# Will this change to a Trainium2 kernel pass its check?

The kernel runs 3 model parts in a row (fnetl, yuan, dsdec) on the 8 cores of one Trainium2 chip. It is written with Tile and Bass and kept as a source tree under src/, which a build step joins into one file. The check builds it, runs it in the instruction-level simulator with the race detector on, and compares the outputs with a reference. The source before the change passes.

## The change

~~~diff
--- a/src/dsdec/stage_attend.py
+++ b/src/dsdec/stage_attend.py
@@ -77,12 +77,12 @@
 def run(kit):
     nc, a, pe, act, dve = kit.nc, kit.arena, kit.pe, kit.act, kit.dve
     with kit.section("dsdec_attend") as s:
-        kit.warm(s, 4, 4)
+        kit.warm(s, 4, 1)
         got = a["GQ"][:, :, 0:30].rearrange("p r (k h) -> p k r h", h=2)
         queries = a["QP"][:, :, :, 0:16].rearrange("p k b (r h) -> p (k b) r h", h=2)
         placed = dve.tick(nc.vector.tensor_copy(queries, got))
         row = new_token.latent_row(kit, 5)
-        kit.stream.feed(16.5, after=(pe, pe.n))
+        kit.stream.feed(until="WU3", after=(pe, pe.n))
         dve.hold(nc.tensor, placed)
         counts = [scores(kit, 0)]
         turned = new_token.turned(kit, row, 7, 3)
--- a/src/dsdec/stage_ffn.py
+++ b/src/dsdec/stage_ffn.py
@@ -8,7 +8,8 @@
     with kit.section("dsdec_ffn") as s:
         ident, total = a["CB"][:, :128], a.bank(0, KD * B)
         nc.tensor.matmul(total, ident, a["X3T"][:], start=True, stop=False)
-        kit.warm(s, 5, 2)
+        kit.warm(s, 5, 4)
+        kit.stream.feed(until="WD3", after=(pe, pe.n))
         dve.tick(zero_tail(nc.vector, a["HID3"]))
         for r in range(8):
             ins = nc.tensor.matmul(total, ident, a["GO"][:, r, :], start=False, stop=r == 7)
@@ -20,7 +21,7 @@
         dve.chain()
         dve.hold(nc.tensor, small_norm.run(kit, a["X4"][:], "dsdec_g_m", a.bank(7, B), squared=squared))
         nc.scalar.preload_act_table(ACTF.Silu)
-        kit.stream.feed(until="WD3", after=(pe, pe.n))
+        pe.hold(nc.sync)
         gate, up = (a.bank(bank, len(FT) * B).rearrange("p (m t) -> p m t", m=len(FT)) for bank in (1, 2))
         for m, (first, count) in enumerate(FT):
             up_from = 64 if count <= 64 else 0
--- a/src/schedule.py
+++ b/src/schedule.py
@@ -51,7 +51,7 @@
     yuan_ffn.run(kit)
     last_rows = [gather(a["P24"][:, part].rearrange("p m t -> p (m t)"), a[f"GX{part}"][:]) for part in range(2)]
     rows = [scatter(a[f"OUT{part}"][:], a[f"IN{part}"][:]) for part in range(2)]
-    send(last_rows[0], rows[0], last_rows[1], rows[1])
+    send(*last_rows, *rows)
 def dsdec(kit):
     nc, a, send = kit.nc, kit.arena, kit.exchange.send
     stage_cache.prepare_weights(kit)
@@ -60,16 +60,14 @@
     stage_enter.run(kit)
     stage_queries.run(kit)
     send(scatter(a["QS"][:], a["GQ"][:]))
+    stage_finish.run(kit)
     stage_attend.run(kit)
     send(scatter(a["CS"][:], a["GC"][:]))
     stage_out.run(kit)
-    send(gather(flat(a["OS"]), a["GO"][:]))
-    stage_finish.run(kit)
+    y1 = nc.dram_tensor("y1_rows", [320, 2048], mybir.dt.bfloat16)
+    send(gather(flat(a["OS"]), a["GO"][:]), to_root(a["Y1R"][:40, :], y1[:, :], lambda r: y1[40 * r : 40 * r + 40, :]))
     dsdec_ffn.run(kit)
-    y1 = nc.dram_tensor("y1_rows", [320, 2048], mybir.dt.bfloat16)
-    rows = to_root(a["Y1R"][:40, :], y1[:, :], lambda r: y1[40 * r : 40 * r + 40, :])
-    last = [to_root(flat(a[f"FS{part}"]), a[f"IN{part}"][:], lambda r, part=part: a[f"IN{part}"][:, r, 0:192]) for part in range(2)]
-    send(rows, *last)
+    send(*(to_root(flat(a[f"FS{part}"]), a[f"IN{part}"][:], lambda r, part=part: a[f"IN{part}"][:, r, 0:192]) for part in range(2)))
     store(kit, kit.outs[1][:, :], y1[:, :])
     dsdec_finish.run(kit)
     for part in range(2):
--- a/src/yuan/stage_finish.py
+++ b/src/yuan/stage_finish.py
@@ -8,8 +8,6 @@
         for part in range(2):
             m = slice(KZ * part, KZ * part + KZ)
             full = fold.receive(kit, s, part, part, first=True)
-            if part == 1:
-                kit.stream.feed(until="WU3", after=(pe, full))
             pe.hold(nc.vector, full)
             bank = a.bank(part, 320).rearrange("p (m t) -> p m t", m=KZ)
             n = dve.tick(nc.vector.tensor_tensor(a["Y1T"][:, m, :], bank, a["X2"][:, m, :], ADD))
~~~

## Review

The diff moves stage_finish.run ahead of stage_attend.run and regroups sends in src/schedule.py. In what order do the stages, sends and stores stand in src/schedule.py before the change?

~~~text
$ cat -n src/schedule.py | sed -n '1,80p'
1	from concourse import mybir
2	from src.common.exchange import gather, scatter, to_root
3	from src.common.kit import Kit
4	from src.dsdec import config as dsdec_config
5	from src.dsdec import loads as dsdec_loads
6	from src.dsdec import stage_attend, stage_cache, stage_enter, stage_out, stage_queries
7	from src.dsdec import stage_ffn as dsdec_ffn
8	from src.dsdec import stage_finish as dsdec_finish
9	from src.fnetl import config as fnetl_config
10	from src.fnetl import loads as fnetl_loads
11	from src.fnetl import stage_ffn, stage_norm, stage_rows
12	from src.yuan import config as yuan_config
13	from src.yuan import loads as yuan_loads
14	from src.yuan import prepare, stage_attention, stage_finish
15	from src.yuan import stage_ffn as yuan_ffn
16	from src.yuan import stage_norm as yuan_norm
17	def spec():
18	    return {**fnetl_config.SPEC, **yuan_config.SPEC, **dsdec_config.SPEC}
19	def flat(t):
20	    return t[:].rearrange("p m t -> p (m t)")
21	def run(tc, ins, outs):
22	    kit = Kit(tc, ins, outs)
23	    kit.stream.plan(fnetl_loads.plan(kit), yuan_loads.plan(kit), dsdec_loads.plan(kit))
24	    fnetl(kit)
25	    yuan(kit)
26	    dsdec(kit)
27	    assert not kit.stream.pending, kit.stream.pending[0].key
28	def gather_halves(kit, name):
29	    kit.exchange.send(*(gather(flat(kit.arena[f"{name}{part}"]), kit.arena[f"IN{part}"][:]) for part in range(2)))
30	def scatter_parts(kit):
31	    kit.exchange.send(*(scatter(kit.arena[f"OUT{part}"][:], kit.arena[f"IN{part}"][:]) for part in range(2)))
32	def store(kit, out, rows):
33	    for _ in kit.exchange.on_root([mybir.EngineType.SP]):
34	        kit.nc.sync.dma_start(out, rows, max_dma_last_dim=2048)
35	def fnetl(kit):
36	    stage_rows.run(kit, kit.nc.scalar.partition_id())
37	    gather_halves(kit, "X1B")
38	    stage_ffn.run(kit)
39	    scatter_parts(kit)
40	    stage_norm.run(kit)
41	def yuan(kit):
42	    a, send = kit.arena, kit.exchange.send
43	    send(gather(flat(a["ZN"]), a["GZ"][:]), to_root(a["Y0R"][:80, :], a["Y0G"][:], lambda r: a["Y0G"][:, r, :]))
44	    prepare.turn_angles(kit, 0)
45	    prepare.zero_short_block(kit)
46	    stage_attention.run(kit)
47	    store(kit, kit.outs[0][:, :].rearrange("(r p) f -> p r f", r=8), a["Y0G"][:])
48	    scatter_parts(kit)
49	    yuan_norm.run(kit)
50	    gather_halves(kit, "H2T")
51	    yuan_ffn.run(kit)
52	    last_rows = [gather(a["P24"][:, part].rearrange("p m t -> p (m t)"), a[f"GX{part}"][:]) for part in range(2)]
53	    rows = [scatter(a[f"OUT{part}"][:], a[f"IN{part}"][:]) for part in range(2)]
54	    send(last_rows[0], rows[0], last_rows[1], rows[1])
55	def dsdec(kit):
56	    nc, a, send = kit.nc, kit.arena, kit.exchange.send
57	    stage_cache.prepare_weights(kit)
58	    stage_cache.turn_sequence(kit, 1)
59	    stage_cache.turn_sequence(kit, 2)
60	    stage_enter.run(kit)
61	    stage_queries.run(kit)
62	    send(scatter(a["QS"][:], a["GQ"][:]))
63	    stage_attend.run(kit)
64	    send(scatter(a["CS"][:], a["GC"][:]))
65	    stage_out.run(kit)
66	    send(gather(flat(a["OS"]), a["GO"][:]))
67	    stage_finish.run(kit)
68	    dsdec_ffn.run(kit)
69	    y1 = nc.dram_tensor("y1_rows", [320, 2048], mybir.dt.bfloat16)
70	    rows = to_root(a["Y1R"][:40, :], y1[:, :], lambda r: y1[40 * r : 40 * r + 40, :])
71	    last = [to_root(flat(a[f"FS{part}"]), a[f"IN{part}"][:], lambda r, part=part: a[f"IN{part}"][:, r, 0:192]) for part in range(2)]
72	    send(rows, *last)
73	    store(kit, kit.outs[1][:, :], y1[:, :])
74	    dsdec_finish.run(kit)
75	    for part in range(2):
76	        cols = slice(1024 * part, 1024 * part + 1024)
77	        nc.sync.dma_start(kit.outs[2][:, cols], a[f"Y2R{part}"][:24, :])
~~~

The order is enter, queries, send QS, attend, send CS, out, send OS, finish, ffn, then one send with y1 rows and FS parts. Which semaphores and counts does src/common/exchange.py use for send and for each arrival?

~~~text
$ cat -n src/common/exchange.py | sed -n '1,80p'
1	from typing import NamedTuple
2	from concourse import mybir
3	from concourse.libnrt import PhysicalAddress, get_dma_mask_from_physical, logical_to_physical_core_id
4	CORES = [list(range(8))]
5	ARMS = 128
6	class Part(NamedTuple):
7	    src: object
8	    dst: object
9	    form: dict
10	    slot: object = None
11	def gather(src, dst):
12	    return Part(src, dst, dict(repeat="R p f -> S p R f"))
13	def scatter(src, dst):
14	    return Part(src, dst, dict(rearrange="R p S f -> S p R f"))
15	def to_root(src, dst, slot):
16	    return Part(src, dst, {}, slot)
17	class Exchange:
18	    def __init__(self, tc):
19	        self.tc = tc
20	    def send(self, *parts):
21	        outs = [part.dst for part in parts]
22	        with self.tc.collective(replica_groups=CORES, shared_outs=outs, sems=len(outs)) as cc:
23	            waits = []
24	            for part, arrived in zip(parts, cc.sems):
25	                if part.slot:
26	                    self._to_root(cc, arrived, part)
27	                else:
28	                    waits.append((part, arrived, cc.remote_dma_broadcast_einops(part.dst, part.src, remote_sem=arrived, **part.form)))
29	            for part, arrived, step in waits:
30	                cc.wait_inc(arrived, step, acquire=[part.dst])
31	        self.tc.no_sync_barrier()
32	    def _to_root(self, cc, arrived, part):
33	        for arm in self.tc.SwitchCoreId([mybir.EngineType.Pool], n=ARMS):
34	            rank, root = place_of(arm)
35	            engines = get_dma_mask_from_physical(int(arm), root.phys)
36	            cc.remote_dma(part.slot(rank), part.src, remote_sem=arrived, pid=root.pnc, routing_id=root.rid, dma_engine_mask=engines)
37	            if rank == 0:
38	                cc.wait_inc(arrived, sum(masks_to_root(arm)), acquire=[part.dst])
39	    def on_root(self, engines):
40	        for arm in self.tc.SwitchCoreId(engines, n=ARMS):
41	            if place_of(arm)[0] == 0:
42	                yield arm
43	def place_of(arm):
44	    rank = arm.logical % 8
45	    return rank, PhysicalAddress.from_phys(logical_to_physical_core_id(arm.logical - rank, arm.node_id_4))
46	def masks_to_root(arm):
47	    cores = [logical_to_physical_core_id(arm.logical + r, arm.node_id_4) for r in range(8)]
48	    return [get_dma_mask_from_physical(core, int(arm)).bit_count() for core in cores]
~~~

Exchange.send gives every part its own semaphore, issues the parts in order, and calls wait_inc in line 30 for broadcast parts, after all parts are issued, and in line 38, in the root's arm, for each root part. What do section and warm of src/common/kit.py do, and where do its lines and its stream object come from?

~~~text
$ cat -n src/common/kit.py | sed -n '1,80p'
1	from src.common.arena import Arena
2	from src.common.exchange import Exchange
3	from src.common.lines import Line
4	from src.common.section import Section
5	from src.common.stream import Stream
6	class Kit:
7	    def __init__(self, tc, ins, outs):
8	        self.tc, self.nc, self.ins, self.outs = tc, tc.nc, ins, outs
9	        nc = tc.nc
10	        self.pe = Line(tc, nc.tensor, "pe")
11	        self.act = Line(tc, nc.scalar, "act")
12	        self.dve = Line(tc, nc.vector, "dve")
13	        self.pool = Line(tc, nc.gpsimd, "pool")
14	        self.lines = (self.pe, self.act, self.dve, self.pool)
15	        self.arena = Arena(nc)
16	        self.stream = Stream(tc)
17	        self.exchange = Exchange(tc)
18	    def section(self, name):
19	        return Section(self, name)
20	    def warm(self, s, bank, microseconds):
21	        nc, zero = self.nc, self.arena["ZERO"]
22	        for _ in range(round(microseconds / 0.11)):
23	            ins = nc.tensor.matmul(self.arena.bank(bank, 256), zero[:, :128], zero[:], start=True, stop=True)
24	        self.pe.tick(ins)
25	        s.ends(self.pe, zero)
~~~

Which tiles does src/dsdec/stage_ffn.py touch around the moved feed to WD3, and what does pe count there?

~~~text
$ cat -n src/dsdec/stage_ffn.py | sed -n '1,80p'
1	from concourse import mybir
2	from src.common.layout import cols, zero_tail
3	from src.dsdec import small_norm
4	from src.dsdec.config import B, FT, KD
5	ACTF, MULT = mybir.ActivationFunctionType, mybir.AluOpType.mult
6	def run(kit):
7	    nc, a, pe, act, dve = kit.nc, kit.arena, kit.pe, kit.act, kit.dve
8	    with kit.section("dsdec_ffn") as s:
9	        ident, total = a["CB"][:, :128], a.bank(0, KD * B)
10	        nc.tensor.matmul(total, ident, a["X3T"][:], start=True, stop=False)
11	        kit.warm(s, 5, 2)
12	        dve.tick(zero_tail(nc.vector, a["HID3"]))
13	        for r in range(8):
14	            ins = nc.tensor.matmul(total, ident, a["GO"][:, r, :], start=False, stop=r == 7)
15	        x4 = total.rearrange("p (m t) -> p m t", m=KD)
16	        pe.hold(nc.scalar, pe.tick(ins))
17	        squared = act.tick(nc.scalar.activation(a["SQ3"][:], x4, ACTF.Square))
18	        act.hold(nc.vector, squared)
19	        dve.tick(nc.vector.tensor_copy(a["X4"][:], x4))
20	        dve.chain()
21	        dve.hold(nc.tensor, small_norm.run(kit, a["X4"][:], "dsdec_g_m", a.bank(7, B), squared=squared))
22	        nc.scalar.preload_act_table(ACTF.Silu)
23	        kit.stream.feed(until="WD3", after=(pe, pe.n))
24	        gate, up = (a.bank(bank, len(FT) * B).rearrange("p (m t) -> p m t", m=len(FT)) for bank in (1, 2))
25	        for m, (first, count) in enumerate(FT):
26	            up_from = 64 if count <= 64 else 0
27	            outs = (gate[:count, m, :], "WG3"), (up[up_from : up_from + count, m, :], "WU3")
28	            for k in range(KD):
29	                for out, name in outs:
30	                    ins = nc.tensor.matmul(out, a[name][:, k, first : first + count], a["H3T"][:, k, :], start=k == 0, stop=k == KD - 1)
31	        full = pe.tick(ins)
32	        pe.hold(nc.scalar, full)
33	        pe.hold(nc.vector, full)
34	        dve.chain()
35	        tail = FT[5][1]
36	        parts = ((128, 0, slice(0, 5)), (tail, 64, slice(5, 6)))
37	        for rows, up_from, m in parts:
38	            gated = act.tick(nc.scalar.activation(a["SG3"][:rows, m, :], gate[:rows, m, :], ACTF.Silu))
39	            act.hold(nc.vector, gated)
40	            factor = up[up_from : up_from + rows, m, :]
41	            made = dve.tick(nc.vector.tensor_tensor(a["HID3"][:rows, m, :], a["SG3"][:rows, m, :], factor, MULT))
42	        s.ends(pe, a["H3T"])
43	        dve.hold(nc.tensor, made)
44	        kit.stream.hold(nc.tensor, "WD3")
45	        for part in range(2):
46	            out = a.bank(3 + part, KD // 2 * B).rearrange("p (m t) -> p m t", m=KD // 2)
47	            for m in range(KD // 2):
48	                for k in range(len(FT)):
49	                    w = a["WDN"][:, k, cols(KD // 2 * part + m)]
50	                    ins = nc.tensor.matmul(out[:, m, :], w, a["HID3"][:, k, :], start=k == 0, stop=k == len(FT) - 1)
51	            line, engine = (act, nc.scalar) if part else (dve, nc.vector)
52	            copy = nc.scalar.copy if part else nc.vector.tensor_copy
53	            pe.hold(engine, pe.tick(ins))
54	            line.tick(copy(a[f"FS{part}"][:], out))
55	            s.ends(line, a[f"FS{part}"])
56	        s.last()
57	        s.ends(pe, *a.get("X3T", "GO", "CB", "SQ3", "ONES_B", "WG3", "WU3", "HID3", "WDN"))
58	        s.ends(act, *a.get("SQ3", "LNR", "EPS", "SG3"))
59	        s.ends(dve, *a.get("X4", "HT3", "H3T", "LNR", "VECB", "SG3", "HID3"))
60	        s.ends_all(pe, act, dve)
~~~

The read of src/dsdec/stage_ffn.py showed matmuls on WG3 and WU3 at line 30 with no stream hold in that file for them; its one stream hold is line 44 for WD3. How do Stream.feed with until and after, and Stream.hold, work in src/common/stream.py?

~~~text
$ cat -n src/common/stream.py | sed -n '1,50p'
1	from collections import namedtuple
2	RING = 12
3	Load = namedtuple("Load", "key target dst src")
4	Ticket = namedtuple("Ticket", "section sem value")
5	def kilobytes(load):
6	    return load.dst.free_nbytes() / 1024
7	class Stream:
8	    def __init__(self, tc):
9	        self.nc = tc.nc
10	        self.sems = [tc.alloc_semaphore(f"stream_{i}") for i in range(RING)]
11	        self.counts = [0] * RING
12	        self.turn = 0
13	        self.section = None
14	        self.pending, self.tickets = [], {}
15	        self.side, self.side_count = tc.alloc_semaphore("stream_side"), 0
16	    def enter(self, section):
17	        self.section, self.counts, self.side_count = section, [0] * RING, 0
18	    def plan(self, *lists):
19	        for loads in lists:
20	            self.pending += loads
21	    def feed(self, size=None, *, until=None, after=None):
22	        if after:
23	            after[0].hold(self.nc.sync, after[1])
24	        if until:
25	            size = sum(map(kilobytes, self.pending[: 1 + max(i for i, x in enumerate(self.pending) if x.key == until)]))
26	        while self.pending and size >= kilobytes(self.pending[0]) - 0.01:
27	            load = self.pending.pop(0)
28	            size -= kilobytes(load)
29	            self.start(load)
30	    def aside(self, engine, loads):
31	        for load in loads:
32	            engine.dma_start(load.dst, load.src).then_inc(self.side, 16)
33	        self.side_count += 16 * len(loads)
34	        for load in loads:
35	            self.section.at(self.side, self.side_count, (load.target,))
36	            self.tickets[load.key] = [Ticket(self.section, self.side, self.side_count)]
37	    def start(self, load):
38	        engine = self.nc.sync
39	        i = self.turn % RING
40	        self.turn += 1
41	        if self.counts[i]:
42	            engine.wait_ge(self.sems[i], self.counts[i])
43	        engine.dma_start(load.dst, load.src).then_inc(self.sems[i], 16)
44	        self.counts[i] += 16
45	        self.section.at(self.sems[i], self.counts[i], (load.target,))
46	        self.tickets.setdefault(load.key, []).append(Ticket(self.section, self.sems[i], self.counts[i]))
47	    def hold(self, engine, *keys):
48	        for ticket in (t for key in keys for t in self.tickets[key]):
49	            if ticket.section is self.section:
50	                engine.wait_ge(ticket.sem, ticket.value)
~~~

Stream.feed takes loads from the head of pending up to the last with the until key, with the wait of after= on sync ahead of them and, by line 42, a wait for each load whose ring semaphore already counts in the section; Stream.hold waits only for tickets of the current section, by line 49. In what order and with which targets does src/dsdec/loads.py list its loads, WU3 and WD3 among them?

~~~text
$ cat -n src/dsdec/loads.py | sed -n '1,30p'
1	from src.common import layout
2	from src.common.stream import Load
3	from src.dsdec.config import HID, KC, MINE, TILES
4	def cache(kit):
5	    a, ins, out = kit.arena, kit.ins, []
6	    for b in range(MINE):
7	        whole = ins["dsdec_lat_past"][b].rearrange("(p t) c -> p t c", t=TILES)
8	        out += [Load("LAT", a["LAT"], a["LAT"][:, b, t : t + 4], whole[:, t : t + 4]) for t in (0, 4)]
9	    rot = ins["dsdec_rot_past"][:, :, :].rearrange("b (p t) c -> p b t c", t=TILES)
10	    return out + [Load("ROT", a["ROT"], a["ROT"][:], rot)]
11	def angles(kit):
12	    t, out = kit.arena["TURN3"], []
13	    for c, name in enumerate(("dsdec_cos", "dsdec_sin")):
14	        out += [Load("TURN3", t, t[32 * h : 32 * h + 32, c : c + 1], kit.ins[name][:, :].rearrange("o e -> e o")) for h in range(2)]
15	    return out
16	def latent(kit, place, name):
17	    return Load(place, kit.arena[place], kit.arena[place][:], kit.ins[name][:, :, :].rearrange("(k p) h e -> p k (h e)", k=KC))
18	def plan(kit):
19	    a, ins, out = kit.arena, kit.ins, angles(kit) + cache(kit)
20	    out += [latent(kit, "WUK", "dsdec_w_uk"), latent(kit, "WUV", "dsdec_w_uv")]
21	    out += layout.load(kit, "WQ3", "dsdec_w_q") + layout.load(kit, "WKV", "dsdec_w_kv")
22	    out.append(Load("GCR", a["GCR"], a["GCR"][:, :], ins["dsdec_g_c"][:].unsqueeze(0).to_broadcast([3, 512])))
23	    src = ins["dsdec_w_o"]
24	    out += [Load("WO3", a["WO3"], a["WO3"][:, h, :], src[128 * h : 128 * h + 128, :]) for h in range(2)]
25	    gate, up = layout.load(kit, "WG3", "dsdec_w_gate", 4), layout.load(kit, "WU3", "dsdec_w_up", 4)
26	    for pair in zip(gate, up):
27	        out += pair
28	    wd, src = a["WDN"], ins["dsdec_w_down"]
29	    out += [Load("WD3", wd, wd[:, k, :], src[128 * k : 128 * k + 128, :]) for k in range(5)]
30	    return out + [Load("WD3", wd, wd[: HID - 640, 5, :], src[640:HID, :])]
~~~

src/dsdec/loads.py lists WG3 and WU3 in pairs at lines 25 to 27 and WD3 into tile WDN at lines 28 to 30. The hazards are per-section semaphore counts and loads in another section. How do sections begin, end and reset counts in src/common/section.py?

~~~text
$ cat -n src/common/section.py | sed -n '1,32p'
1	class Section:
2	    def __init__(self, kit, name):
3	        self.kit, self.done = kit, {}
4	        self.guard = kit.tc.tile_critical(name=name, done=self.done)
5	    def __enter__(self):
6	        for line in self.kit.lines:
7	            line.n = 0
8	        self.kit.arena.touched.clear()
9	        self.kit.arena.used.clear()
10	        self.kit.stream.enter(self)
11	        self.guard.__enter__()
12	        return self
13	    def ends(self, line, *tensors):
14	        self.at(line.sem, line.n, tensors)
15	    def ends_all(self, *lines):
16	        for line in lines:
17	            self.ends(line, *(self.kit.arena.banks[i] for i in sorted(self.kit.arena.touched)))
18	    def at(self, sem, value, tensors):
19	        self.done.setdefault((sem, value), []).extend(t[:] for t in tensors)
20	    def last(self):
21	        for line in self.kit.lines:
22	            if line.n:
23	                line.chain()
24	                line.tick(line.engine.nop())
25	                self.at(line.sem, line.n, ())
26	    def __exit__(self, *exc):
27	        listed = {t.name for tensors in self.done.values() for t in tensors}
28	        missing = {name for name in self.kit.arena.used if self.kit.arena.placed[name].name not in listed}
29	        assert exc[0] or not missing, f"done= leaves out {sorted(missing)}: the section would drain"
30	        for line in self.kit.lines:
31	            assert exc[0] or not line.n or (line.sem, line.n) in self.done, "last() is missing"
32	        return self.guard.__exit__(*exc)
~~~

src/common/section.py resets every line's n, clears the arena's records of use, and hands Tile a done map of semaphore value to tensors; arena tiles used in the section and left out raise at line 29. What do tick, hold and chain of a line do in src/common/lines.py, and what is the default count of hold?

~~~text
$ cat -n src/common/lines.py | sed -n '1,13p'
1	class Line:
2	    def __init__(self, tc, engine, name):
3	        self.engine = engine
4	        self.sem = tc.alloc_semaphore(f"line_{name}")
5	        self.n = 0
6	    def tick(self, instruction):
7	        instruction.then_inc(self.sem, 1)
8	        self.n += 1
9	        return self.n
10	    def hold(self, engine, count=None):
11	        engine.wait_ge(self.sem, self.n if count is None else count)
12	    def chain(self):
13	        self.engine.wait_ge(self.sem, self.n)
~~~

src/common/lines.py makes hold a bare wait_ge on the line's semaphore, so the changed dsdec/stage_ffn.py puts a last wait on sync with no load behind it there. Which lines of docs/ describe done of tile_critical, its semaphores' reset and the waits of the engines in it?

~~~text
$ grep -rnE 'done=|done entr|no wait on it|last value|back to zero|reset.*semaphore|semaphore.*reset' docs
(library or docs, not printed)
~~~

The grep pointed to docs/trainium-docs/programming-models/02-tile.md lines 118 to 175 on critical sections with done. What do these lines demand of waits, of values counted from the section's entry, and of semaphores shared by sections?

~~~text
$ cat -n docs/trainium-docs/programming-models/02-tile.md | sed -n '116,178p'
(library or docs, not printed)
~~~

By line 157 of that page Tile carries a listed semaphore's count from section to section and holds an increment back until the section before has reached its count; by line 153 later code that depends on what a body does with a listed tile is held for the tile's value. The grouping of sends remains: which lines of lib/concourse/tile.py speak of a collective's sems, shared_outs and wait_inc?

~~~text
$ grep -rnE 'wait_inc|shared_outs|local_sem|sems=' lib/concourse/tile.py
(library or docs, not printed)
~~~

The grep showed wait_inc at line 727 of lib/concourse/tile.py. The y1 arrival is now announced on the root inside a Switch arm ahead of a later collective: what do lines 727 to 800 of lib/concourse/tile.py say of wait_inc in arms and the next ready signal?

~~~text
$ cat -n lib/concourse/tile.py | sed -n '727,800p'
(library or docs, not printed)
~~~

By lines 756 to 760 of lib/concourse/tile.py totals on a slot may differ between arms, and the join brings the other arms up to the largest. Likely the changed kernel passes; the unseen point is the detector's rule.

## Verdict

1. The change runs stage_finish before attend, sends y1 with OS, feeds what is left up to WU3 in attend and WD3 early in ffn, and reorders yuan's last send.
2. Loads: they go to listed tiles, and Tile makes body instructions wait for earlier users (02-tile.md 153). WU3 was still pending after attend's old feed. Stream.hold for WD3 stays in the same section as its loads.
3. Counts: listed semaphores keep counting and increments wait for the previous section (157), so sync's trailing wait in ffn is met by PE's earlier ticks. The detector's own rule was not seen.
4. Sends: each part has its own slot; in the OS send both transfers stand ahead of the wait_inc calls. The join brings the other arms up to the largest total (tile.py 756-760), so y1 announced in the root's arm alone is likely no obstacle. The y1 store waits through acquire.
5. The risk that weighs most is the root wait ahead of a later collective; it is taken as closed.

Forecast: passes.

## The check

~~~text
tile_stack_fnetl_yuan_dsdec.py: 41 modules, 1777 lines
Relative error of output 0 in the simulator: 2.731e-03
Relative error of output 1 in the simulator: 6.265e-03
Relative error of output 2 in the simulator: 7.225e-03
1 passed
~~~

## What the pass rests on

The check passed, with relative errors of 2.731e-03, 6.265e-03 and 7.225e-03. The last WU3 load now starts in stage_attend, and WU3 is read two stages later by the matmul printed at dsdec/stage_ffn.py line 30, without a hold there. Into how many loads, with which key and target, does src/common/layout.py split WU3?

~~~text
$ cat -n src/common/layout.py | sed -n '1,12p'
1	from src.common.stream import Load
2	def cols(block):
3	    return slice(128 * block, 128 * block + 128)
4	def load(kit, place, name, pieces=1):
5	    a, src = kit.arena[place], kit.ins[name]
6	    blocks = src.shape[0] // 128
7	    whole, step = src[:, :].rearrange("(k p) f -> p k f", k=blocks), blocks // pieces
8	    return [Load(place, a, a[:, i : i + step, :], whole[:, i : i + step, :]) for i in range(0, blocks, step)]
9	def zero_tail(engine, t):
10	    last = t.shape[1] - 1
11	    engine.memset(t[32:64, last, :], 0.0)
12	    return engine.memset(t[64:128, last, :], 0.0)
~~~

src/common/layout.py line 8 splits WU3 into 4 loads, each with key WU3 and the whole tile as target, and src/common/stream.py line 45 lists the tile at each load's value. What does the check print when the last of these 4 loads keeps its semaphore value in done but no longer names the tile there?

The change loads the last WU3 piece in stage_attend, and dsdec/stage_ffn.py reads it in a later section with no stream hold. What makes PE wait for it is likely the done entry of src/common/stream.py line 45. Without the tile under the last load's value, Tile takes WU3 as finished when the earlier pieces are. The bytes should arrive well before the matmul, so the values should stay right, but no order binds the last DMA to PE, and the race detector should report it.

~~~diff
--- a/src/common/stream.py
+++ b/src/common/stream.py
@@ -42,7 +42,8 @@
             engine.wait_ge(self.sems[i], self.counts[i])
         engine.dma_start(load.dst, load.src).then_inc(self.sems[i], 16)
         self.counts[i] += 16
-        self.section.at(self.sems[i], self.counts[i], (load.target,))
+        last = load.key == "WU3" and all(x.key != "WU3" for x in self.pending)
+        self.section.at(self.sems[i], self.counts[i], () if last else (load.target,))
         self.tickets.setdefault(load.key, []).append(Ticket(self.section, self.sems[i], self.counts[i]))
     def hold(self, engine, *keys):
         for ticket in (t for key in keys for t in self.tickets[key]):
~~~

The race detector likely raises RaceCondition, a data race, on WU3, between the last WU3 load on the sync queue and a matmul of PE in dsdec/stage_ffn.py; the build should not refuse it.

~~~text
tile_stack_fnetl_yuan_dsdec.py: 41 modules, 1778 lines
E   concourse.bass_interp.WorkerRaceCondition: Worker process crashed during simulation: 1 (exit code 1), 2 (exit code 1), 3 (exit code 1), 4 (exit code 1), 5 (exit code 1), 6 (exit code 1), 7 (exit code 1), 8 (exit code 1)
E   Worker 1 raised bass_rust.RaceCondition: Single-core race (core 0)
E   READ(timed_kernel/WU3_118) without proper synchronization with prior op WRITE(timed_kernel/WU3_118) that updates stream_11 to 96, but this READ only waited on stream_11 >= 80. The prior op is SDMA packets on HWDGE queue of SP (qSPDynamicHW) engines 0,1,2,3,4,5,6,7,8,9,10,11,12,13,14,15 (#72 on engine 0).
E   Prior Instruction I-2893 :  SP DMACopy wait:S[stream_11]>=80 out=[dt.bfloat16@timed_kernel/WU3_118_set+8208:[[10944, 128], [684, 4], [1, 684]]] in=[dt.bfloat16@dsdec_w_up_set+1050624:[[684, 128], [87552, 4], [1, 684]]] queue=qSPDynamicHW mode=Copy oob_is_err=True cce_op=AluOpType.bypass single_packet=False ant_dge_precooked=True  update:S[stream_11]+=16 layer=timed_kernel
E   Current Instruction I-3379 :  PE Matmult out=[dt.float32@bank2_set:[[512, 128], [1, 24]]] in=[dt.bfloat16@timed_kernel/H3T_2650_set+288:[[384, 128], [1, 24]], dt.bfloat16@timed_kernel/WU3_118_set+8208:[[10944, 128], [1, 128]]] start_tensor_calc=False stop_tensor_calc=False tile_size=(128, 128) tile_position=(0, 0)  layer=timed_kernel
E   Prior WRITE AP: PhysicalAccessPattern(ap=[[10944, 128], [684, 4], [1, 684]], offset=8208, dtype=dt.bfloat16, dynamic_ap_info=None, memref='timed_kernel/WU3_118', memsetref='timed_kernel/WU3_118_set', shape_register=None, bass_ap=None)
E   Current READ AP: PhysicalAccessPattern(ap=[[10944, 128], [1, 128]], offset=8208, dtype=dt.bfloat16, dynamic_ap_info=None, memref='timed_kernel/WU3_118', memsetref='timed_kernel/WU3_118_set', shape_register=None, bass_ap=None)
E   Shadow view of prior WRITE:1883
E   Shadow view of current READ:2020
E   Prior Instruction Traceback:
E     File "test_sim_stack_fnetl_yuan_dsdec.py", line 1161, in test_tile_stack_fnetl_yuan_dsdec
E       _rtest()
E     File "test_sim_stack_fnetl_yuan_dsdec.py", line 867, in test_tile_stack_fnetl_yuan_dsdec
E       _ret = tile_stack_fnetl_yuan_dsdec_kernel(tc, ins, outs)
E     File "src/main.py:5, in tile_stack_fnetl_yuan_dsdec_kernel
E       schedule__run(tc, ins, outs)
E     File "src/schedule.py:26, in schedule__run
E       schedule__dsdec(kit)
E     File "src/schedule.py:64, in schedule__dsdec
E       dsdec_stage_attend__run(kit)
E     File "src/dsdec/stage_attend.py:85, in dsdec_stage_attend__run
E       kit.stream.feed(until="WU3", after=(pe, pe.n))
E     File "src/common/stream.py:29, in feed
E       self.start(load)
E     File "src/common/stream.py:43, in start
E       engine.dma_start(load.dst, load.src).then_inc(self.sems[i], 16)
E   Current Instruction Traceback:
E     File "test_sim_stack_fnetl_yuan_dsdec.py", line 1161, in test_tile_stack_fnetl_yuan_dsdec
E       _rtest()
E     File "test_sim_stack_fnetl_yuan_dsdec.py", line 867, in test_tile_stack_fnetl_yuan_dsdec
E       _ret = tile_stack_fnetl_yuan_dsdec_kernel(tc, ins, outs)
E     File "src/main.py:5, in tile_stack_fnetl_yuan_dsdec_kernel
E       schedule__run(tc, ins, outs)
E     File "src/schedule.py:26, in schedule__run
E       schedule__dsdec(kit)
E     File "src/schedule.py:69, in schedule__dsdec
E       dsdec_stage_ffn__run(kit)
E     File "src/dsdec/stage_ffn.py:31, in dsdec_stage_ffn__run
E       ins = nc.tensor.matmul(out, a[name][:, k, first : first + count], a["H3T"][:, k, :], start=k == 0, stop=k == dsdec_config__KD - 1)
E   caused by RuntimeError: in instruction I-3379: OpDebugInfo(OpDebugInfoData { op_name: None, tensorizer_id: None, filename: Some("tile_stack_fnetl_yuan_dsdec.py"), lineno: Some(867), bass_funcname: Some("dsdec_stage_ffn__run"), kernel_name: Some("test_tile_stack_fnetl_yuan_dsdec:timed_kernel"), 
E   (The other workers' errors are in this exception's `raised`, and on stderr.)
1 failed
~~~

## Why

The changed kernel passes. Its last WU3 load now starts in stage_attend on the sync queue, and PE reads WU3 later in dsdec/stage_ffn.py, where the stream hold names WD3 and not WU3. In src/common/stream.py line 45, each load's semaphore value is listed in done with its tile. When the last WU3 load kept its value but lost the tile, worker 1 raised RaceCondition: the load raises stream_11 to 96, while the matmul had waited only for 80. That run isolates this entry; neither run isolates the earlier stage_finish, the y1 send moved beside OS, the early WD3 feed or yuan's reordered send.

To carry away: WU3, loaded last in one section and read in a later one without a stream hold, passed with every load's value naming the tile and raced when the last did not.

Read before the verdict: src/schedule.py:1-80, src/common/exchange.py:1-80, src/common/kit.py:1-80, src/dsdec/stage_ffn.py:1-80, src/common/stream.py:1-50, src/dsdec/loads.py:1-30, src/common/section.py:1-32, src/common/lines.py:1-13, docs/trainium-docs/programming-models/02-tile.md:116-178, lib/concourse/tile.py:727-800.
